# Will this change to a Trainium2 kernel pass its check?

The kernel runs 3 model parts in a row (pe, gru, lumina) on the 8 cores of one Trainium2 chip. It is written with Tile and Bass and kept as a source tree under src/, which a build step joins into one file. The check builds it, runs it in the instruction-level simulator with the race detector on, and compares the outputs with a reference. The source before the change passes.

## The change

~~~diff
--- a/src/gru/section.py
+++ b/src/gru/section.py
@@ -36,8 +36,8 @@
             if step + 1 < c.STEPS:
                 drive.share(nc, a, t, s, step + 1, 1)
                 down_e(nc, a, t, s, e, 7)
-                warm(nc, a, t, 0 if step < 2 else 4)
             recur.turn_state(nc, a, t, k, s, step, "on")
+            warm(nc, a, t, 2 if step < 4 else 0)
         out.last(nc, a, t, s)
         s.dn.wait(nc.sync, 1)
         tk |= l_load.gate_up(nc, t, ins, stream)
--- a/src/pe/attention.py
+++ b/src/pe/attention.py
@@ -6,22 +6,28 @@
 AX = mybir.AxisListType
 BLOCKS = (512, 768, 1024, 0, 256)
 Q, PER = 256, 5
-PAIRS = (0, 4, 6)
+PAIRS = (6, 0, 4)
 AB = ("A", "B")
 FLOOR, UNSAFE = 2.0**-60, 2.0**-58
 def head(h):
     return slice(64 * h, 64 * h + 64)
+def pair_of(n):
+    if n < PER:
+        return (0, 4)[n % 2], n - 2
+    return PAIRS[(n - PER) % 3], n - 3 if n > PER else -1
 def scores(nc, a, t, s, n):
-    b, pair = n // PER, PAIRS[n % 3]
-    s.ex.wait(nc.tensor, n - 2)
+    b, (pair, before) = n // PER, pair_of(n)
+    s.ex.wait(nc.tensor, before + 1)
     if n == 0:
+        s.ro.wait(nc.tensor, 10)
+        s.nq.wait(nc.tensor, 2)
+        s.fr.wait(nc.tensor, 3)
+        s.ht.wait(nc.tensor, 10)
+    if n == 1:
+        s.t1.wait(nc.tensor, 5)
+    if n == PER:
         s.ro.wait(nc.tensor, 12)
         s.nq.wait(nc.tensor, 3)
-        s.ht.wait(nc.tensor, 10)
-        s.fr.wait(nc.tensor, 3)
-    if n == 1:
-        s.t1.wait(nc.tensor, 6)
-    if n == 2:
         s.vv.wait(nc.tensor, 5)
     q = slice(BLOCKS[b], BLOCKS[b] + Q)
     for kt in range(2):
@@ -33,14 +39,15 @@
     s.kb.wait(nc.scalar, 5)
     s.st2.wait(nc.scalar, n + 1)
     s.po.wait(nc.scalar, n - 2)
-    s.ex.up(nc.scalar.activation(t["PT"][:, n % 3, :], a.bank(PAIRS[n % 3], 1024), AF.Exp, bias=t["ksm"][:, 7:8], scale=c.SCALE))
+    s.ex.up(nc.scalar.activation(t["PT"][:, n % 3, :], a.bank(pair_of(n)[0], 1024), AF.Exp, bias=t["ksm"][:, 7:8], scale=c.SCALE))
 def weigh(nc, a, t, s, n):
     b = n // PER
     s.ex.wait(nc.tensor, n + 1)
     if n % PER == 0:
         s.nd.wait(nc.tensor, 2 * b - 2)
-        s.vv.wait(nc.tensor, 5)
         s.nk.wait(nc.tensor, 3)
+        s.nq.wait(nc.tensor, 3 if b else 0)
+    s.vv.wait(nc.tensor, 5 if n == PER - 1 else 4)
     for kt in range(2):
         j = 2 * (n % PER) + kt
         for h in range(2):
@@ -79,11 +86,12 @@
     s.fm.up(v.tensor_reduce(out=t["fm"][0:1, 6:7], in_=row, axis=AX.X, op=ALU.min))
     s.fm.wait(v, 7)
     s.fm.up(v.tensor_scalar(t["flag"][:, :], t["fm"][0:1, 6:7], UNSAFE, None, ALU.is_le))
-def programs(nc, a, t, k, s):
+def programs(nc, a, t, k, s, late):
     steps = PER * len(BLOCKS)
     for n in range(2):
         scores(nc, a, t, s, n)
     for n in range(steps):
+        late(n)
         if n + 2 < steps:
             scores(nc, a, t, s, n + 2)
         exponentials(nc, a, t, s, n)
--- a/src/pe/front.py
+++ b/src/pe/front.py
@@ -4,28 +4,22 @@
 from src.pe import attention, ln_a, load, proj, qkv
 from src.pe import config as c
 PE = """H12 T0 H3 T1 H2 B K0 T2 Q0 V0 T3 V1 x0 y0 c0 c1 c2 T4 c3 c4 c5 T5 K1 Q1 T6 k0 q0 T7 k1 V2 x1 T8 q1 y1 V3 T9
-        K2 V4 k2 Q2 x2 q2 y2"""
-ACT = "T0 W T1 B K0 T2 Q0 D0 V0 T3 V1 D1 c0 c1 c2 T4 y0 c3 c4 c5 T5 K1 Q1 T6 T7 V2 T8 y1 V3 T9 K2 V4 Q2 y2"
+        K2 x2 k2"""
+ACT = "T0 W T1 B K0 T2 Q0 D0 V0 T3 V1 D1 c0 c1 c2 T4 y0 c3 c4 c5 T5 K1 Q1 T6 T7 V2 T8 y1 V3 T9 K2"
 DVE = """S0 G0 S1 N0 G1 A W S2 N1 G2 S3 N2 G3 S4 N3 G4 F0 x0 y0 S5 N4 G5 X0 S6 N5 G6 S7 N6 G7 S8 N7 G8 S9 N8 G9 F1 x1 y1
-         k0 q0 N9 X1 k1 q1 x2 k2 X2 Z y2 q2"""
+         k0 q0 N9 X1 k1 q1 x2 X2 Z k2"""
+LATE = (("V4", "V4", ""), ("Q2", "Q2", "y2"), ("y2 q2", "y2", "q2"))
 UNIT = {"K": lambda g: 2 * g, "Q": lambda g: 2 * g + 1}
 NORM = {"x": "K", "y": "Q"}
 def steps(order):
     for step in order.split():
         yield step[0], int(step[1:] or 0)
 def section(tc, a, t, k, ins, stream):
-    nc = tc.nc
+    nc, tk = tc.nc, {}
     s = Sems(tc, "pf", own="ws fin", pe="bm tr ct pj rt nr pv st2 po fl", act="be ht cd cs qb nq vv ex",
              dve="fr vec st ag hr t1 qc ro sq nk kb cl fm rc nd kl", pool="ve rs wo")
-    done = {}
-    a.used.clear()
-    with tc.tile_critical(name="pe_front", done=done):
-        tk = load.first(nc, t, ins, stream)
-        nc.scalar.preload_act_table_set("natural_log_exp_and_others")
-        tk |= load.second(nc, t, ins, stream, tk)
-        for i in range(c.TILES):
-            ln_a.rstd(nc, t, k, s, i)
-        for op, i in steps(PE):
+    def pe(order):
+        for op, i in steps(order):
             if op == "T":
                 ln_a.transpose(nc, a, t, k, s, i)
             elif op == "B":
@@ -42,7 +36,8 @@
                 qkv.project(nc, a, t, s, UNIT[op](i))
             else:
                 qkv.rotate(nc, a, t, k, s, UNIT[op.upper()](i))
-        for op, i in steps(ACT):
+    def act(order):
+        for op, i in steps(order):
             if op == "D":
                 qkv.duplicate(nc, t, s, stream, tk, i)
             elif op == "W":
@@ -59,7 +54,8 @@
                 qkv.store_norms(nc, a, t, s, 2 * i + 1)
             else:
                 qkv.add_bias(nc, a, t, s, UNIT[op](i))
-        for op, i in steps(DVE):
+    def dve(order):
+        for op, i in steps(order):
             if op == "S":
                 ln_a.stats(nc, t, s, stream, tk, i)
             elif op == "G":
@@ -80,11 +76,25 @@
                 ln_a.scale_weights(nc, t, s, stream, tk, nc.vector, range(3, 8))
             else:
                 qkv.combine(nc, a, t, s, UNIT[op.upper()](i))
-        attention.programs(nc, a, t, k, s)
+    def late(n):
+        for engine, order in zip((pe, act, dve), LATE[n] if n < len(LATE) else ()):
+            engine(order)
+    done = {}
+    a.used.clear()
+    with tc.tile_critical(name="pe_front", done=done):
+        tk.update(load.first(nc, t, ins, stream))
+        nc.scalar.preload_act_table_set("natural_log_exp_and_others")
+        tk.update(load.second(nc, t, ins, stream, tk))
+        for i in range(c.TILES):
+            ln_a.rstd(nc, t, k, s, i)
+        pe(PE)
+        act(ACT)
+        dve(DVE)
+        attention.programs(nc, a, t, k, s, late)
         s.vv.wait(nc.sync, 5)
         s.ro.wait(nc.sync, 12)
         tk["w_down"] = load.down(nc, t, ins, stream, 1)
-        tk |= l_load.modulation(nc, t, ins, stream)
+        tk.update(l_load.modulation(nc, t, ins, stream))
         proj.fold_scale(nc, t, s, stream, tk)
         close(nc, a, s, done, "dve act pe pool")
     return tk
--- a/src/pe/qkv.py
+++ b/src/pe/qkv.py
@@ -3,6 +3,8 @@
 from src.pe import config as c
 AF = mybir.ActivationFunctionType
 ALU = mybir.AluOpType
+def turn_bank(m):
+    return 7 if m == 5 else 4 + m % 2
 def unit(m):
     at, n = c.GROUPS[m // 2]
     return (0 if m % 2 else 1), at, n, ("QA", "QB") if m % 2 else ("KA", "KB")
@@ -53,14 +55,14 @@
     s.qb.wait(nc.tensor, m + 1)
     s.cs.wait(nc.tensor, 6)
     s.t1.wait(nc.tensor, m - 1)
-    s.rt.up(nc.tensor.matmul(a.bank(4 + m % 2, n), lhsT=k.rot, rhs=t["qk0"][:, col, at : at + n], start=True, stop=True))
+    s.rt.up(nc.tensor.matmul(a.bank(turn_bank(m), n), lhsT=k.rot, rhs=t["qk0"][:, col, at : at + n], start=True, stop=True))
 def combine(nc, a, t, s, m):
     col, at, n, names = unit(m)
     cols = slice(at, at + n)
     q, tmp = t["qk0"][:, col, cols], t["rope_tmp"][:, m % 2, 0:n]
     s.cs.wait(nc.vector, 6)
     s.rt.wait(nc.vector, m + 1)
-    s.t1.up(nc.vector.tensor_tensor(out=tmp, in0=a.bank(4 + m % 2, n), in1=t["sinT"][:, cols], op=ALU.mult))
+    s.t1.up(nc.vector.tensor_tensor(out=tmp, in0=a.bank(turn_bank(m), n), in1=t["sinT"][:, cols], op=ALU.mult))
     s.qc.up(nc.vector.tensor_tensor(out=q, in0=q, in1=t["cosT"][:, cols], op=ALU.mult))
     s.qc.wait(nc.vector, m + 1)
     for h, name in enumerate(names):
~~~

## Review

Nothing has been printed yet besides the change itself, which changes the PSUM pairs of the attention score steps, the PSUM bank of turn 5 and the warm calls. What does the unchanged attention.py do in scores, exponentials, weigh and the normalisation that follows?

~~~text
$ cat -n src/pe/attention.py | sed -n '1,80p'
1	from concourse import mybir
2	from src.common import attend
3	from src.pe import config as c
4	AF = mybir.ActivationFunctionType
5	ALU = mybir.AluOpType
6	AX = mybir.AxisListType
7	BLOCKS = (512, 768, 1024, 0, 256)
8	Q, PER = 256, 5
9	PAIRS = (0, 4, 6)
10	AB = ("A", "B")
11	FLOOR, UNSAFE = 2.0**-60, 2.0**-58
12	def head(h):
13	    return slice(64 * h, 64 * h + 64)
14	def scores(nc, a, t, s, n):
15	    b, pair = n // PER, PAIRS[n % 3]
16	    s.ex.wait(nc.tensor, n - 2)
17	    if n == 0:
18	        s.ro.wait(nc.tensor, 12)
19	        s.nq.wait(nc.tensor, 3)
20	        s.ht.wait(nc.tensor, 10)
21	        s.fr.wait(nc.tensor, 3)
22	    if n == 1:
23	        s.t1.wait(nc.tensor, 6)
24	    if n == 2:
25	        s.vv.wait(nc.tensor, 5)
26	    q = slice(BLOCKS[b], BLOCKS[b] + Q)
27	    for kt in range(2):
28	        j = 2 * (n % PER) + kt
29	        for h, x in enumerate(AB):
30	            last = nc.tensor.matmul(a.bank(pair + h, Q, at=Q * kt), lhsT=t["K" + x][:, 128 * j : 128 * j + 128], rhs=t["Q" + x][:, q], start=True, stop=True)
31	    s.st2.up(last)
32	def exponentials(nc, a, t, s, n):
33	    s.kb.wait(nc.scalar, 5)
34	    s.st2.wait(nc.scalar, n + 1)
35	    s.po.wait(nc.scalar, n - 2)
36	    s.ex.up(nc.scalar.activation(t["PT"][:, n % 3, :], a.bank(PAIRS[n % 3], 1024), AF.Exp, bias=t["ksm"][:, 7:8], scale=c.SCALE))
37	def weigh(nc, a, t, s, n):
38	    b = n // PER
39	    s.ex.wait(nc.tensor, n + 1)
40	    if n % PER == 0:
41	        s.nd.wait(nc.tensor, 2 * b - 2)
42	        s.vv.wait(nc.tensor, 5)
43	        s.nk.wait(nc.tensor, 3)
44	    for kt in range(2):
45	        j = 2 * (n % PER) + kt
46	        for h in range(2):
47	            last = nc.tensor.matmul(a.bank(2 + b % 2, Q, at=Q * h), lhsT=t["V"][:, j, 64 * h : 64 * h + 128], rhs=t["PT"][:, n % 3, 512 * h + Q * kt : 512 * h + Q * kt + Q],
48	                                    start=j == 0 and h == 0, stop=j == c.TILES - 1, skip_group_check=True)
49	    s.po.up(last)
50	def slots(t, b, h):
51	    at = BLOCKS[b]
52	    if at < c.FIRST:
53	        return t["send_e"][head(h), at // 64 : at // 64 + 4, :], lambda x: x.rearrange("p (r i) -> p r i", r=4)
54	    step = (at - c.FIRST) // 128
55	    out = t["send_g"][head(h), :, :].rearrange("p r (t i) -> p t r i", t=6)[:, step : step + 2, :, :]
56	    return out, lambda x: x.rearrange("p (t r i) -> p t r i", t=2, r=8)
57	def divide(nc, a, t, s, b):
58	    v, bank = nc.vector, 2 + b % 2
59	    s.po.wait(v, PER * b + PER)
60	    cl, rc = t["cl"][:, b % 2, :], t["rc"][:, b % 2, :]
61	    for h in range(2):
62	        s.cl.up(v.tensor_scalar(cl[head(h)], a.bank(bank, Q, rows=head(1 - h), at=Q * h), FLOOR, None, ALU.max))
63	    s.cl.wait(v, 2 * b + 2)
64	    s.fm.up(v.tensor_reduce(out=t["fm"][:, b : b + 1], in_=cl, axis=AX.X, op=ALU.min))
65	    s.rc.up(v.reciprocal(rc, cl))
66	    s.rc.wait(v, b + 1)
67	    for h in range(2):
68	        out, cut = slots(t, b, h)
69	        s.nd.up(attend.weigh(nc, out, cut(a.bank(bank, Q, rows=head(h), at=Q * h)), cut(rc[head(h)])))
70	def report(nc, a, t, k, s):
71	    v = nc.vector
72	    s.fm.wait(v, 5)
73	    s.fm.up(v.tensor_reduce(out=t["fm"][:, 5:6], in_=t["fm"][:, 0:5], axis=AX.X, op=ALU.min))
74	    s.fm.wait(nc.tensor, 6)
75	    s.ex.wait(nc.tensor, PER * len(BLOCKS))
76	    row = a.bank(0, 128, rows=slice(0, 1))
77	    s.fl.up(nc.tensor.matmul(row, lhsT=t["fm"][:, 5:6], rhs=k.ident32[:, :], start=True, stop=True))
78	    s.fl.wait(v, 1)
79	    s.fm.up(v.tensor_reduce(out=t["fm"][0:1, 6:7], in_=row, axis=AX.X, op=ALU.min))
80	    s.fm.wait(v, 7)
~~~

That listing gave scores, exponentials, weigh, divide and report up to line 80, with weigh using bank 2 + b % 2. What does the loop in programs do after line 80, in which order are the steps issued?

~~~text
$ cat -n src/pe/attention.py | sed -n '80,110p'
80	    s.fm.wait(v, 7)
81	    s.fm.up(v.tensor_scalar(t["flag"][:, :], t["fm"][0:1, 6:7], UNSAFE, None, ALU.is_le))
82	def programs(nc, a, t, k, s):
83	    steps = PER * len(BLOCKS)
84	    for n in range(2):
85	        scores(nc, a, t, s, n)
86	    for n in range(steps):
87	        if n + 2 < steps:
88	            scores(nc, a, t, s, n + 2)
89	        exponentials(nc, a, t, s, n)
90	        weigh(nc, a, t, s, n)
91	        if n % PER == PER - 1:
92	            divide(nc, a, t, s, n // PER)
93	            if n // PER == 1:
94	                k.late(nc, s)
95	    report(nc, a, t, k, s)
~~~

The lines of attention.py up to 80 showed the scores and weigh steps and their waits. What do the operations named in PE, ACT and DVE of front.py call, and in which order are they emitted in the unchanged source?

~~~text
$ cat -n src/pe/front.py | sed -n '1,80p'
1	from src.common.sems import Sems, close
2	from src.common.warm import warm
3	from src.lumina import load as l_load
4	from src.pe import attention, ln_a, load, proj, qkv
5	from src.pe import config as c
6	PE = """H12 T0 H3 T1 H2 B K0 T2 Q0 V0 T3 V1 x0 y0 c0 c1 c2 T4 c3 c4 c5 T5 K1 Q1 T6 k0 q0 T7 k1 V2 x1 T8 q1 y1 V3 T9
7	        K2 V4 k2 Q2 x2 q2 y2"""
8	ACT = "T0 W T1 B K0 T2 Q0 D0 V0 T3 V1 D1 c0 c1 c2 T4 y0 c3 c4 c5 T5 K1 Q1 T6 T7 V2 T8 y1 V3 T9 K2 V4 Q2 y2"
9	DVE = """S0 G0 S1 N0 G1 A W S2 N1 G2 S3 N2 G3 S4 N3 G4 F0 x0 y0 S5 N4 G5 X0 S6 N5 G6 S7 N6 G7 S8 N7 G8 S9 N8 G9 F1 x1 y1
10	         k0 q0 N9 X1 k1 q1 x2 k2 X2 Z y2 q2"""
11	UNIT = {"K": lambda g: 2 * g, "Q": lambda g: 2 * g + 1}
12	NORM = {"x": "K", "y": "Q"}
13	def steps(order):
14	    for step in order.split():
15	        yield step[0], int(step[1:] or 0)
16	def section(tc, a, t, k, ins, stream):
17	    nc = tc.nc
18	    s = Sems(tc, "pf", own="ws fin", pe="bm tr ct pj rt nr pv st2 po fl", act="be ht cd cs qb nq vv ex",
19	             dve="fr vec st ag hr t1 qc ro sq nk kb cl fm rc nd kl", pool="ve rs wo")
20	    done = {}
21	    a.used.clear()
22	    with tc.tile_critical(name="pe_front", done=done):
23	        tk = load.first(nc, t, ins, stream)
24	        nc.scalar.preload_act_table_set("natural_log_exp_and_others")
25	        tk |= load.second(nc, t, ins, stream, tk)
26	        for i in range(c.TILES):
27	            ln_a.rstd(nc, t, k, s, i)
28	        for op, i in steps(PE):
29	            if op == "T":
30	                ln_a.transpose(nc, a, t, k, s, i)
31	            elif op == "B":
32	                ln_a.biases(nc, a, t, s, stream, tk)
33	            elif op == "H":
34	                warm(nc, a, t, i, 7)
35	            elif op in "xy":
36	                qkv.norms(nc, a, t, k, s, UNIT[NORM[op]](i))
37	            elif op == "c":
38	                qkv.table_block(nc, a, t, k, s, i)
39	            elif op == "V":
40	                qkv.values(nc, a, t, s, i)
41	            elif op in "KQ":
42	                qkv.project(nc, a, t, s, UNIT[op](i))
43	            else:
44	                qkv.rotate(nc, a, t, k, s, UNIT[op.upper()](i))
45	        for op, i in steps(ACT):
46	            if op == "D":
47	                qkv.duplicate(nc, t, s, stream, tk, i)
48	            elif op == "W":
49	                ln_a.scale_weights(nc, t, s, stream, tk, nc.scalar, range(3))
50	            elif op == "T":
51	                ln_a.evacuate(nc, a, t, s, i)
52	            elif op == "B":
53	                ln_a.store_biases(nc, a, t, s, stream, tk)
54	            elif op == "c":
55	                qkv.store_block(nc, a, t, s, i)
56	            elif op == "V":
57	                qkv.store_values(nc, a, t, s, i)
58	            elif op == "y":
59	                qkv.store_norms(nc, a, t, s, 2 * i + 1)
60	            else:
61	                qkv.add_bias(nc, a, t, s, UNIT[op](i))
62	        for op, i in steps(DVE):
63	            if op == "S":
64	                ln_a.stats(nc, t, s, stream, tk, i)
65	            elif op == "G":
66	                ln_a.aggregate(nc, t, s, i)
67	            elif op == "N":
68	                ln_a.normalize(nc, t, s, i)
69	            elif op in "xy":
70	                qkv.square(nc, t, s, UNIT[NORM[op]](i))
71	            elif op == "X":
72	                qkv.store_norms(nc, a, t, s, 2 * i)
73	            elif op == "F":
74	                qkv.frame(nc, t, s, i)
75	            elif op == "Z":
76	                qkv.key_bound(nc, t, s)
77	            elif op == "A":
78	                ln_a.gain(nc, t, s, stream, tk)
79	            elif op == "W":
80	                ln_a.scale_weights(nc, t, s, stream, tk, nc.vector, range(3, 8))
~~~

The lines of attention.py up to 80 showed that scores reads KA, KB, QA and QB and writes PSUM pairs. What do the functions of qkv.py wait for, write and increment, and which banks do they use?

~~~text
$ cat -n src/pe/qkv.py | sed -n '1,80p'
1	from concourse import mybir
2	from src.common import rope
3	from src.pe import config as c
4	AF = mybir.ActivationFunctionType
5	ALU = mybir.AluOpType
6	def unit(m):
7	    at, n = c.GROUPS[m // 2]
8	    return (0 if m % 2 else 1), at, n, ("QA", "QB") if m % 2 else ("KA", "KB")
9	def frame(nc, t, s, part):
10	    for name, half in ((("QA", 64), ("QB", 0)), (("KA", 64), ("KB", 0)))[part]:
11	        last = nc.vector.memset(t[name][half : half + 64, :], 0.0)
12	    s.fr.up(last)
13	    if part:
14	        s.fr.wait(nc.vector, 2)
15	        for name, row in (("KA", 64), ("KB", 0)):
16	            last = nc.vector.memset(t[name][row : row + 1, :], 1.0)
17	        s.fr.up(last)
18	def duplicate(nc, t, s, stream, tk, j):
19	    for ticket in tk["cs"][3 * j : 3 * j + 3]:
20	        stream.need(nc.scalar, ticket)
21	    for h in range(2):
22	        s.cd.up(rope.duplicate(nc, t["csrow"], t["csdup"], c.TILES, j, h))
23	def block(x):
24	    return x // 3, *((0, 4, 0), (512, 4, 4), (1024, 2, 8))[x % 3]
25	def table_block(nc, a, t, k, s, x):
26	    j, at, w, tile = block(x)
27	    s.cd.wait(nc.tensor, 2 * j + 2)
28	    s.cs.wait(nc.tensor, x - 1)
29	    for n in range(w):
30	        last = rope.transpose(nc, t["csdup"], j, tile + n, w, n, k.ident, a.bank(4 + x % 2, 128 * w))
31	    s.ct.up(last)
32	def store_block(nc, a, t, s, x):
33	    j, at, w, _ = block(x)
34	    s.ct.wait(nc.scalar, x + 1)
35	    s.cs.up(nc.scalar.copy(t[("cosT", "sinT")[j]][:, at : at + 128 * w], a.bank(4 + x % 2, 128 * w)))
36	def project(nc, a, t, s, m):
37	    col, at, n, _ = unit(m)
38	    s.ws.wait(nc.tensor, 8)
39	    s.ht.wait(nc.tensor, (at + n) // 128)
40	    s.nk.wait(nc.tensor, (m - 2) // 2 + 1 if m > 1 and m % 2 == 0 else 0)
41	    s.nq.wait(nc.tensor, (m - 2) // 2 + 1 if m > 1 and m % 2 else 0)
42	    ps = a.bank(2 + m % 2, n)
43	    for ch in range(c.K):
44	        last = nc.tensor.matmul(ps, lhsT=t["wqkv"][:, col, ch, :], rhs=t["hT"][:, ch, at : at + n], start=ch == 0, stop=ch == c.K - 1)
45	    s.pj.up(last)
46	def add_bias(nc, a, t, s, m):
47	    col, at, n, _ = unit(m)
48	    s.be.wait(nc.scalar, 2)
49	    s.pj.wait(nc.scalar, m + 1)
50	    s.qb.up(nc.scalar.activation(t["qk0"][:, col, at : at + n], a.bank(2 + m % 2, n), AF.Identity, bias=t["beff"][:, col : col + 1]))
51	def rotate(nc, a, t, k, s, m):
52	    col, at, n, _ = unit(m)
53	    s.qb.wait(nc.tensor, m + 1)
54	    s.cs.wait(nc.tensor, 6)
55	    s.t1.wait(nc.tensor, m - 1)
56	    s.rt.up(nc.tensor.matmul(a.bank(4 + m % 2, n), lhsT=k.rot, rhs=t["qk0"][:, col, at : at + n], start=True, stop=True))
57	def combine(nc, a, t, s, m):
58	    col, at, n, names = unit(m)
59	    cols = slice(at, at + n)
60	    q, tmp = t["qk0"][:, col, cols], t["rope_tmp"][:, m % 2, 0:n]
61	    s.cs.wait(nc.vector, 6)
62	    s.rt.wait(nc.vector, m + 1)
63	    s.t1.up(nc.vector.tensor_tensor(out=tmp, in0=a.bank(4 + m % 2, n), in1=t["sinT"][:, cols], op=ALU.mult))
64	    s.qc.up(nc.vector.tensor_tensor(out=q, in0=q, in1=t["cosT"][:, cols], op=ALU.mult))
65	    s.qc.wait(nc.vector, m + 1)
66	    for h, name in enumerate(names):
67	        rows = slice(64 * h, 64 * h + 64)
68	        s.ro.up(nc.vector.tensor_tensor(out=t[name][rows, cols], in0=q[rows], in1=tmp[rows], op=ALU.add))
69	MARGIN = 1 + 1 / 64
70	def square(nc, t, s, m):
71	    col, at, n, _ = unit(m)
72	    q = t["qk0"][:, col, at : at + n]
73	    s.qb.wait(nc.vector, m + 1)
74	    s.nr.wait(nc.vector, m - 1)
75	    s.sq.up(nc.vector.tensor_tensor(out=t[f"sq{m % 2}"][:, 0:n], in0=q, in1=q, op=ALU.mult))
76	def norms(nc, a, t, k, s, m):
77	    col, _, n, _ = unit(m)
78	    s.sq.wait(nc.tensor, m + 1)
79	    rhs = t[f"sq{m % 2}"][:, 0:n]
80	    if col:
~~~

Those lines showed rotate and combine on bank 4 + m % 2 and project on bank 2 + m % 2 guarded by nk and nq. Which banks, counts and waits do norms, store_norms, values, store_values and key_bound use?

~~~text
$ cat -n src/pe/qkv.py | sed -n '66,145p'
66	    for h, name in enumerate(names):
67	        rows = slice(64 * h, 64 * h + 64)
68	        s.ro.up(nc.vector.tensor_tensor(out=t[name][rows, cols], in0=q[rows], in1=tmp[rows], op=ALU.add))
69	MARGIN = 1 + 1 / 64
70	def square(nc, t, s, m):
71	    col, at, n, _ = unit(m)
72	    q = t["qk0"][:, col, at : at + n]
73	    s.qb.wait(nc.vector, m + 1)
74	    s.nr.wait(nc.vector, m - 1)
75	    s.sq.up(nc.vector.tensor_tensor(out=t[f"sq{m % 2}"][:, 0:n], in0=q, in1=q, op=ALU.mult))
76	def norms(nc, a, t, k, s, m):
77	    col, _, n, _ = unit(m)
78	    s.sq.wait(nc.tensor, m + 1)
79	    rhs = t[f"sq{m % 2}"][:, 0:n]
80	    if col:
81	        last = nc.tensor.matmul(a.bank(2 + m % 2, n), lhsT=k.head_mean, rhs=rhs, start=True, stop=True)
82	    else:
83	        for h in range(2):
84	            row = slice(64 - 64 * h, 65 - 64 * h)
85	            last = nc.tensor.matmul(a.bank(2 + m % 2, n, rows=row), lhsT=k.head_mean[:, 64 * h : 64 * h + 1], rhs=rhs, start=True, stop=True)
86	    s.nr.up(last)
87	def store_norms(nc, a, t, s, m):
88	    col, at, n, names = unit(m)
89	    if col:
90	        s.nr.wait(nc.vector, m + 1)
91	        s.nk.up(nc.vector.tensor_reduce(out=t["ksm"][:, m // 2 : m // 2 + 1], in_=a.bank(2 + m % 2, n), axis=mybir.AxisListType.X, op=ALU.max))
92	    else:
93	        s.nr.wait(nc.scalar, m + 1)
94	        s.fr.wait(nc.scalar, 1)
95	        for h, name in enumerate(names):
96	            row = slice(64 - 64 * h, 65 - 64 * h)
97	            last = nc.scalar.activation(t[name][row, at : at + n], a.bank(2 + m % 2, n, rows=row), AF.Copy, scale=-c.HEAD / 2 * MARGIN)
98	        s.nq.up(last)
99	def key_bound(nc, t, s):
100	    v, x = nc.vector, t["ksm"]
101	    s.nk.wait(v, 3)
102	    s.kb.up(v.tensor_reduce(out=x[:, 4:5], in_=x[:, 0:3], axis=mybir.AxisListType.X, op=ALU.max))
103	    s.kb.wait(v, 1)
104	    for h in range(2):
105	        s.kb.up(v.tensor_copy(x[64 * h : 64 * h + 64, 5:6], x[64 - 64 * h : 128 - 64 * h, 4:5]))
106	    s.kb.wait(v, 3)
107	    s.kb.up(v.tensor_tensor(out=x[:, 6:7], in0=x[:, 4:5], in1=x[:, 5:6], op=ALU.max))
108	    s.kb.wait(v, 4)
109	    s.kb.up(v.tensor_scalar(x[:, 7:8], x[:, 6:7], -c.SCALE * c.HEAD / 2 * MARGIN, None, ALU.mult))
110	def values(nc, a, t, s, v):
111	    s.ws.wait(nc.tensor, 8)
112	    s.ht.wait(nc.tensor, 2 * v + 2)
113	    s.be.wait(nc.tensor, 3)
114	    s.vv.wait(nc.tensor, v - 1)
115	    for i in range(2):
116	        ps = a.bank(6 + v % 2, 128, at=128 * i)
117	        for ch in range(c.K):
118	            nc.tensor.matmul(ps, lhsT=t["hT"][:, ch, 128 * (2 * v + i) : 128 * (2 * v + i) + 128], rhs=t["wqkv"][:, 2, ch, :], start=ch == 0, stop=False)
119	        last = nc.tensor.matmul(ps, lhsT=t["ones"][0:1, :], rhs=t["bvrow"][:, :], start=False, stop=True)
120	    s.pv.up(last)
121	def store_values(nc, a, t, s, v):
122	    s.pv.wait(nc.scalar, v + 1)
123	    out = t["V"][:, 2 * v : 2 * v + 2, :].rearrange("p n (x d) -> p n x d", x=3)[:, :, 0::2, :]
124	    s.vv.up(nc.scalar.copy(out, a.bank(6 + v % 2, 256).rearrange("p (n x d) -> p n x d", n=2, x=2)))
~~~

The front.py lines up to 80 named Sems without its body. What do wait and up in src/common do with counts below one?

~~~text
$ grep -rnE . src/common/sems.py
1:ENGINES = {"pe": "tensor", "act": "scalar", "dve": "vector", "pool": "gpsimd"}
2:class Sem:
3:    def __init__(self, tc, name):
4:        self.sem = tc.alloc_semaphore(name)
5:        self.n = self.base = 0
6:        self.seen = {}
7:    def rebase(self):
8:        self.base = self.n
9:        return self
10:    def count(self):
11:        return self.n - self.base
12:    def up(self, inst, by=1):
13:        inst.then_inc(self.sem, by)
14:        self.n += by
15:        return self.count()
16:    def wait(self, engine, value):
17:        key = str(engine.engine)
18:        value += self.base
19:        if value > self.base and value > self.seen.get(key, 0):
20:            engine.wait_ge(self.sem, value)
21:            self.seen[key] = value
22:class Sems:
23:    banks = {}
24:    def __init__(self, tc, section, own="", **by_engine):
25:        for name in own.split():
26:            setattr(self, name, Sem(tc, f"{section}_{name}"))
27:        for engine, names in by_engine.items():
28:            bank = self.banks.setdefault((id(tc), engine), [])
29:            for i, name in enumerate(names.split()):
30:                if i == len(bank):
31:                    bank.append(Sem(tc, f"{engine}_{i}"))
32:                assert not hasattr(self, name), name
33:                setattr(self, name, bank[i].rebase())
34:def close(nc, a, s, done, engines, early=(), dram=()):
35:    for sem, names in early:
36:        done[(sem.sem, sem.n)] = a.whole(*names)
37:    for e in engines.split():
38:        s.fin.up(getattr(nc, ENGINES[e]).drain(fusable=True))
39:    done[(s.fin.sem, s.fin.n)] = a.touched(*[n for _, names in early for n in names]) + list(dram)
~~~

The lines showed that Sem.wait drops a wait already seen. Hazards so far: scores(6) overwriting pair 0 while exponentials(4) reads it, since pair_of(6) names step 3 but pair_of(4) is pair 0; bank 7 in turn 5 and bank 3 in Q2. The hazard on pair 0 lies in PSUM, and the printed lines so far do not say whether the detector covers PSUM. Which files in lib/concourse mention a race check or detector?

~~~text
$ grep -rnE '[Rr]ace.?(detect|check|cond)|data race|semaphore race' lib/concourse
(library or docs, not printed)
~~~

Whether the pair 0 hazard is reported depends on the detector, which the grep placed in lib/concourse/race_detector.pyi. Does that detector cover PSUM?

~~~text
$ cat -n lib/concourse/race_detector.pyi | sed -n '1,80p'
(library or docs, not printed)
~~~

The printed attention lines use a.bank(pair, 1024) and a.bank(pair + h, Q, at). How does the bank method place a bank in PSUM, so that pair 0 covers banks 0 and 1?

~~~text
$ grep -rnE 'def bank|def bank_bf|PSUM|psum|BANK' src/common
src/common/arena.py:8:BANK = 512
src/common/arena.py:22:        self.pairs = [nc.alloc_psum_tensor(f"banks{2 * i}{2 * i + 1}", [128, 2 * BANK], F32) for i in range(4)]
src/common/arena.py:35:    def bank(self, i, cols=BANK, rows=slice(0, 128), at=0):
src/common/arena.py:36:        start = BANK * (i % 2) + at
src/common/arena.py:37:        assert start + cols <= 2 * BANK
src/common/arena.py:40:    def bank_bf(self, i, cols=2 * BANK, rows=slice(0, 128), at=0):
~~~

Pair 0 holds banks 0 and 1. The change shows w_down loaded behind vv 5 and ro 12. Open is what w_down lies over, since Q2, y2 and q2 now run later. Where are w_down, sq1, qk0, rope_tmp and PT placed?

~~~text
$ grep -rnE '"(w_down|sq0|sq1|qk0|rope_tmp|PT|hT|wqkv|ksm|cosT|sinT|bvrow)"|w_down.*:|sq[01]' src
src/main.py:6:    return cols | vecs | {"gru_h0": (MESH, None), "lumina_w_down": (MESH, None)}
src/pe/mlp.py:27:        stream.need(nc.tensor, tk["w_down"][m // 4])
src/pe/mlp.py:28:        last = nc.tensor.matmul(a.bank(2 + n, rows=slice(0, 96)), lhsT=t["hid"][:, m, 0:96], rhs=t["w_down"][:, m, 512 * n : 512 * n + 512], start=i == 0, stop=i == M - 1)
src/pe/mlp.py:33:        last = nc.tensor.matmul(a.bank(6, rows=slice(64 * n, 64 * n + 64)), lhsT=t["hid"][:, m, 96:160], rhs=t["w_down"][:, m, 512 * n : 512 * n + 512], start=i == 0, stop=i == M - 1)
src/pe/front.py:86:        tk["w_down"] = load.down(nc, t, ins, stream, 1)
src/pe/attention_true_max.py:34:        p = t["PT"][:, n % 3, :]
src/pe/plan.py:4:    "hT": ("A", 20480, (128, 8, 1280), BF),
src/pe/plan.py:6:    "wqkv": ("A", 47104, (128, 3, 8, 128), BF),
src/pe/plan.py:10:    "qk0": ("A", 57344, (128, 2, 1280), BF),
src/pe/plan.py:12:    "w_down": ("A", 0, (128, 32, 1024), BF),
src/pe/plan.py:25:    "ksm": ("D", 3776, (128, 8), F32),
src/pe/plan.py:29:    "cosT": ("D", 4096, (128, 1280), BF),
src/pe/plan.py:30:    "sinT": ("D", 6656, (128, 1280), BF),
src/pe/plan.py:36:    "bvrow": ("D", 18176, (1, 128), BF),
src/pe/plan.py:38:    "sq0": ("D", 25600, (128, 512), BF),
src/pe/plan.py:39:    "sq1": ("D", 26624, (128, 512), BF),
src/pe/plan.py:40:    "rope_tmp": ("D", 32768, (128, 2, 512), BF),
src/pe/plan.py:41:    "PT": ("D", 19456, (128, 3, 1024), BF),
src/pe/ln_a.py:28:    s.be.up(nc.scalar.copy(t["bvrow"][:, :], a.bank(1, 128, rows=slice(0, 1), at=64)))
src/pe/ln_a.py:34:        out, w, g = t["wqkv"][:, :, ch, :], t["wraw"][:, :, ch, :], t["gain"][:, ch : ch + 1]
src/pe/ln_a.py:65:    s.ht.up(nc.scalar.copy(t["hT"][:, :, 128 * i : 128 * i + 128], ps))
src/pe/attention.py:36:    s.ex.up(nc.scalar.activation(t["PT"][:, n % 3, :], a.bank(PAIRS[n % 3], 1024), AF.Exp, bias=t["ksm"][:, 7:8], scale=c.SCALE))
src/pe/attention.py:47:            last = nc.tensor.matmul(a.bank(2 + b % 2, Q, at=Q * h), lhsT=t["V"][:, j, 64 * h : 64 * h + 128], rhs=t["PT"][:, n % 3, 512 * h + Q * kt : 512 * h + Q * kt + Q],
src/pe/back.py:48:        tk["w_down"] = load.down(nc, t, ins, stream, 0) + tk["w_down"]
src/pe/load.py:46:    return [stream.load(nc.sync, t["w_down"][:, 4 * m : 4 * m + 4, :], w[:, 4 * m : 4 * m + 4, :]) for m in range(4 * part, 4 * part + 4)]
src/pe/qkv.py:35:    s.cs.up(nc.scalar.copy(t[("cosT", "sinT")[j]][:, at : at + 128 * w], a.bank(4 + x % 2, 128 * w)))
src/pe/qkv.py:44:        last = nc.tensor.matmul(ps, lhsT=t["wqkv"][:, col, ch, :], rhs=t["hT"][:, ch, at : at + n], start=ch == 0, stop=ch == c.K - 1)
src/pe/qkv.py:50:    s.qb.up(nc.scalar.activation(t["qk0"][:, col, at : at + n], a.bank(2 + m % 2, n), AF.Identity, bias=t["beff"][:, col : col + 1]))
src/pe/qkv.py:56:    s.rt.up(nc.tensor.matmul(a.bank(4 + m % 2, n), lhsT=k.rot, rhs=t["qk0"][:, col, at : at + n], start=True, stop=True))
src/pe/qkv.py:60:    q, tmp = t["qk0"][:, col, cols], t["rope_tmp"][:, m % 2, 0:n]
src/pe/qkv.py:63:    s.t1.up(nc.vector.tensor_tensor(out=tmp, in0=a.bank(4 + m % 2, n), in1=t["sinT"][:, cols], op=ALU.mult))
src/pe/qkv.py:64:    s.qc.up(nc.vector.tensor_tensor(out=q, in0=q, in1=t["cosT"][:, cols], op=ALU.mult))
src/pe/qkv.py:72:    q = t["qk0"][:, col, at : at + n]
src/pe/qkv.py:91:        s.nk.up(nc.vector.tensor_reduce(out=t["ksm"][:, m // 2 : m // 2 + 1], in_=a.bank(2 + m % 2, n), axis=mybir.AxisListType.X, op=ALU.max))
src/pe/qkv.py:100:    v, x = nc.vector, t["ksm"]
src/pe/qkv.py:118:            nc.tensor.matmul(ps, lhsT=t["hT"][:, ch, 128 * (2 * v + i) : 128 * (2 * v + i) + 128], rhs=t["wqkv"][:, 2, ch, :], start=ch == 0, stop=False)
src/pe/qkv.py:119:        last = nc.tensor.matmul(ps, lhsT=t["ones"][0:1, :], rhs=t["bvrow"][:, :], start=False, stop=True)
src/lumina/mlp.py:26:    for ticket in tk["lw_down"]:
src/lumina/mlp.py:30:        last = nc.tensor.matmul(a.bank(3 * u + n), lhsT=t["lhid"][:, m, 128 * u : 128 * u + 128], rhs=t["lw_down"][:, m, 512 * n : 512 * n + 512], start=m == 0, stop=m == 3)
src/lumina/plan.py:30:    "lw_down": ("C", 0, (128, 4, 1536), BF),
(41 lines in all)
~~~

Those lines put PT at D 19456 with 3 x 1024 two-byte values, so it ends at 25600 where sq0 starts, and w_down at A 0. sq1, rope_tmp and bvrow now live beside the first attention steps. Which other tiles of src/pe/plan.py lie in D there, such as cl, rc, fm or V, and which lie in A?

~~~text
$ cat -n src/pe/plan.py | sed -n '1,70p'
1	from src.common.arena import BF, F32, I32
2	PLAN = {
3	    "x": ("A", 0, (128, 10, 1024), BF),
4	    "hT": ("A", 20480, (128, 8, 1280), BF),
5	    "wraw": ("A", 40960, (128, 3, 8, 128), BF),
6	    "wqkv": ("A", 47104, (128, 3, 8, 128), BF),
7	    "hrow0": ("A", 53248, (128, 1024), BF),
8	    "hrow1": ("A", 55296, (128, 1024), BF),
9	    "hrow2": ("D", 30720, (128, 1024), BF),
10	    "qk0": ("A", 57344, (128, 2, 1280), BF),
11	    "csrow": ("A", 62464, (128, 2, 10, 32), BF),
12	    "w_down": ("A", 0, (128, 32, 1024), BF),
13	    "w_up0": ("B", 0, (128, 8, 2048), BF),
14	    "w_up1": ("B", 32768, (128, 8, 2048), BF),
15	    "w_o": ("C", 0, (128, 8, 1024), BF),
16	    "csdup": ("D", 19456, (128, 2, 10, 128), BF),
17	    "vec": ("D", 3136, (128, 48), F32),
18	    "gain": ("D", 3328, (128, 8), F32),
19	    "bqk": ("D", 3872, (128, 2), BF),
20	    "gb_a": ("D", 3424, (128, 2, 8), BF),
21	    "mv": ("D", 3456, (128, 16, 2), F32),
22	    "rs": ("D", 3584, (128, 16), F32),
23	    "beff": ("D", 3648, (128, 4), F32),
24	    "raw": ("D", 3680, (128, 2, 12), F32),
25	    "ksm": ("D", 3776, (128, 8), F32),
26	    "fm": ("D", 3808, (128, 8), F32),
27	    "flag": ("D", 3840, (1, 1), I32),
28	    "fmx": ("D", 2912, (128, 2, 3), F32),
29	    "cosT": ("D", 4096, (128, 1280), BF),
30	    "sinT": ("D", 6656, (128, 1280), BF),
31	    "QA": ("D", 9216, (128, 1280), BF),
32	    "QB": ("D", 11776, (128, 1280), BF),
33	    "KA": ("D", 28160, (128, 1280), BF),
34	    "KB": ("D", 61440, (128, 1280), BF),
35	    "V": ("D", 14336, (128, 10, 192), BF),
36	    "bvrow": ("D", 18176, (1, 128), BF),
37	    "bvraw": ("D", 18432, (1, 128), BF),
38	    "sq0": ("D", 25600, (128, 512), BF),
39	    "sq1": ("D", 26624, (128, 512), BF),
40	    "rope_tmp": ("D", 32768, (128, 2, 512), BF),
41	    "PT": ("D", 19456, (128, 3, 1024), BF),
42	    "nmx": ("D", 27648, (128, 10, 2), BF),
43	    "rc": ("D", 30720, (128, 2, 256), F32),
44	    "cl": ("D", 32768, (128, 2, 256), F32),
45	    "send_g": ("D", 34816, (128, 8, 96), BF),
46	    "send_e": ("D", 36352, (128, 8, 64), BF),
47	    "recv_g": ("D", 37376, (128, 8, 96), BF),
48	    "recv_e": ("D", 38912, (128, 8, 64), BF),
49	    "xo_g": ("D", 39936, (96, 1024), BF),
50	    "xo_e": ("D", 41984, (128, 512), BF),
51	    "bc_g": ("D", 43008, (128, 4, 1024), BF),
52	    "bc_e": ("D", 51200, (128, 4, 512), BF),
53	    "xb_g": ("D", 55296, (96, 1024), F32),
54	    "xb_e": ("D", 59392, (128, 512), F32),
55	    "h2T": ("D", 61440, (128, 8, 160), BF),
56	    "ones": ("D", 64000, (128, 128), BF),
57	    "vrow": ("D", 64256, (48, 128), BF),
58	    "hid": ("D", 4096, (128, 32, 160), BF),
59	    "bb_g": ("D", 19456, (96, 1024), F32),
60	    "bb_e": ("D", 23552, (128, 512), F32),
61	    "h2_g": ("D", 25600, (96, 1024), BF),
62	    "h2_e": ("D", 27648, (128, 512), BF),
63	    "y_g": ("D", 28672, (96, 1024), BF),
64	    "y_e": ("D", 30720, (128, 512), BF),
65	}
~~~

plan.py shows PT at D 19456 to 25600, below sq0 and sq1, and cl over rope_tmp, where the vector engine last writes rope_tmp in q2 and writes cl in divide, after q2 in its order; w_down waits for vv 5 and ro 12. The hazard left is scores(6) against exponentials(4) on banks 0 and 1. Does the run report that unordered pair as a race?

## Verdict

1. The change starts attention on two pairs (0, 4), moves V4, Q2, y2 and q2 between its steps, and puts turn 5 on bank 7.
2. Bank 7: values(3) is read by vv 4, which weigh(0) awaits before rotate(5); scores(5) awaits ro 12 and vv 5 before pair 6. Closed.
3. Bank 3: project(5) awaits nq 2; scores(5) and weigh(5) await nq 3. Closed.
4. Queues: tensor order V4, scores 2, weigh 0, Q2, scores 3, weigh 1, y2, q2 meets scalar V4, exp 0, Q2, exp 1, y2, exp 2 and vector y2, q2 with no cycle.
5. Memory: PT ends at D 25600, where sq0 begins; cl lies over rope_tmp, but divide(0) awaits po 5, which weigh(4) raises after scores(5) has awaited ro 12, the last add of q2. w_down awaits vv 5 and ro 12. Closed.
6. Weightiest: pair_of(4) is (0, 2) and pair_of(6) is (0, 3). Before, step n awaited ex n - 2, the last user of its pair. Now scores(6) awaits ex 4, which is exponentials(3); the last reader of banks 0 and 1 is exponentials(4), ex 5. On the tensor engine scores(6) stands before weigh(4), the first to await ex 5, and weigh(3) ahead of it awaits ex 4. Nothing orders the overwrite after the read, so it fires as a race in PSUM, which PsumBankConflict in race_detector.pyi covers.

Forecast: data race.

## The check

~~~text
tile_stack_pe_gru_lumina.py: 47 modules, 2103 lines
E   concourse.bass_interp.WorkerRaceCondition: Worker process crashed during simulation: 1 (exit code 1), 2 (exit code 1), 3 (exit code 1), 4 (exit code 1), 5 (exit code 1), 6 (exit code 1), 7 (exit code 1), 8 (exit code 1)
E   Worker 1 raised bass_rust.PsumBankConflict: PSUM bank conflict (core 0): PE WRITE(banks01) and the earlier Activation READ(banks01) both use PSUM bank 0, partitions 0-31, and nothing orders them: the earlier instruction is Activation instruction #48 and engine PE is only synchronized with Activation instructions through #47. Two engines may not access one 2048-byte PSUM bank within the same 32-partition quadrant at the same time, reads included and whether or not their bytes overlap (here partitions 0-127 on Activation and 0-127 on PE): the bank is one single-ported RAM per partition and the hardware does not arbitrate. On trn2 the NEFF runs to completion and NRT reports TRAINIUM_NC_ERROR_TYPE_PSUM_COLLISION (NRT_EXEC_COMPLETED_WITH_ERR, code 1004), a colliding read can return corrupted data and a colliding Activation or DVE write is mostly dropped; measured for every pairing of a PE write, an Activation read or write and a DVE read or write in one block, clean across quadrants and across banks. Order the two with a semaphore wait, or put them on different banks. (neuron-cc's sch
E   Prior Instruction I-1063 : ACT Activation wait:S[pe_8]>=2 out=[dt.bfloat16@timed_kernel/PT_146_set+1024:[[3072, 128], [1, 1024]]] in=[dt.float32@banks01_set:[[1024, 128], [1, 1024]], dt.float32@timed_kernel/ksm_130_set+7:[[8, 128], [1, 1]], 0.125, 0] func=ActivationFunctionType.Exp  update:S[act_7]++1 layer=timed_kernel
E   Current Instruction I-1057 :  PE Matmult out=[dt.float32@banks01_set:[[1024, 128], [1, 256]]] in=[dt.bfloat16@timed_kernel/QA_136_set+768:[[1280, 128], [1, 256]], dt.bfloat16@timed_kernel/KA_138_set+256:[[1280, 128], [1, 128]]] start_tensor_calc=True stop_tensor_calc=True tile_size=(128, 128) tile_position=(0, 0)  layer=timed_kernel
E   Prior READ AP: PhysicalAccessPattern(ap=[[1024, 128], [1, 1024]], offset=0, dtype=dt.float32, dynamic_ap_info=None, memref='banks01', memsetref='banks01_set', shape_register=None, bass_ap=None)
E   Current WRITE AP: PhysicalAccessPattern(ap=[[1024, 128], [1, 256]], offset=0, dtype=dt.float32, dynamic_ap_info=None, memref='banks01', memsetref='banks01_set', shape_register=None, bass_ap=None)
E   Prior Instruction Traceback:
E     File "test_sim_stack_pe_gru_lumina.py", line 1161, in test_tile_stack_pe_gru_lumina
E       _rtest()
E     File "test_sim_stack_pe_gru_lumina.py", line 867, in test_tile_stack_pe_gru_lumina
E       _ret = tile_stack_pe_gru_lumina_kernel(tc, ins, outs)
E     File "src/main.py:8, in tile_stack_pe_gru_lumina_kernel
E       schedule__run(tc, ins, outs)
E     File "src/schedule.py:35, in schedule__run
E       tk = common_exchange__scatter(tc, [(t["recv_g"][:, :, :], t["send_g"][:, :, :]), (t["recv_e"][:, :, :], t["send_e"][:, :, :])], body=before_mix)
E     File "src/common/exchange.py:6, in common_exchange__scatter
E       made = body()
E     File "src/schedule.py:30, in before_mix
E       tk = pe_front__section(tc, a, t, k, ins, stream)
E     File "src/pe/front.py:93, in pe_front__section
E       pe_attention__programs(nc, a, t, k, s, late)
E     File "src/pe/attention.py:97, in pe_attention__programs
E       pe_attention__exponentials(nc, a, t, s, n)
E     File "src/pe/attention.py:42, in pe_attention__exponentials
E       s.ex.up(nc.scalar.activation(t["PT"][:, n % 3, :], a.bank(pe_attention__pair_of(n)[0], 1024), pe_attention__AF.Exp, bias=t["ksm"][:, 7:8], scale=pe_config__SCALE))
E   Current Instruction Traceback:
E     File "test_sim_stack_pe_gru_lumina.py", line 1161, in test_tile_stack_pe_gru_lumina
E       _rtest()
E     File "test_sim_stack_pe_gru_lumina.py", line 867, in test_tile_stack_pe_gru_lumina
E       _ret = tile_stack_pe_gru_lumina_kernel(tc, ins, outs)
E     File "src/main.py:8, in tile_stack_pe_gru_lumina_kernel
E       schedule__run(tc, ins, outs)
E     File "src/schedule.py:35, in schedule__run
E       tk = common_exchange__scatter(tc, [(t["recv_g"][:, :, :], t["send_g"][:, :, :]), (t["recv_e"][:, :, :], t["send_e"][:, :, :])], body=before_mix)
E     File "src/common/exchange.py:6, in common_exchange__scatter
E       made = body()
E     File "src/schedule.py:30, in before_mix
E       tk = pe_front__section(tc, a, t, k, ins, stream)
E     File "src/pe/front.py:93, in pe_front__section
E       pe_attention__programs(nc, a, t, k, s, late)
...
E       pe_attention__scores(nc, a, t, s, n + 2)
E     File "src/pe/attention.py:36, in pe_attention__scores
E       last = nc.tensor.matmul(a.bank(pair + h, pe_attention__Q, at=pe_attention__Q * kt), lhsT=t["K" + x][:, 128 * j : 128 * j + 128], rhs=t["Q" + x][:, q], start=True, stop=True)
E   (The other workers' errors are in this exception's `raised`, and on stderr.)
1 failed
~~~

## Finding the cause

The run answered yes: the matmul of scores writes banks01 while the exponential of scalar instruction 48 reads it, with the tensor engine only synchronized through 47. Which lines of src/ use PAIRS or pair_of?

~~~text
$ grep -rnE 'PAIRS|pair_of|pair = |attention\.' src
src/pe/front.py:93:        attention.programs(nc, a, t, k, s, late)
src/pe/attention_true_max.py:4:from src.pe.attention import AB, BLOCKS, PAIRS, PER, Q, head, slots
src/pe/attention_true_max.py:29:        pair = PAIRS[n % 3]
src/pe/attention.py:9:PAIRS = (6, 0, 4)
src/pe/attention.py:14:def pair_of(n):
src/pe/attention.py:17:    return PAIRS[(n - PER) % 3], n - 3 if n > PER else -1
src/pe/attention.py:19:    b, (pair, before) = n // PER, pair_of(n)
src/pe/attention.py:42:    s.ex.up(nc.scalar.activation(t["PT"][:, n % 3, :], a.bank(pair_of(n)[0], 1024), AF.Exp, bias=t["ksm"][:, 7:8], scale=c.SCALE))
src/lumina/sections.py:17:            attention.score(nc, a, t, s, u, hs)
src/lumina/sections.py:18:        attention.turn_maxima(nc, a, t, k, s)
src/lumina/sections.py:20:            attention.scores(nc, a, t, s, h)
src/lumina/sections.py:22:            attention.weigh(nc, a, t, s, h)
src/lumina/sections.py:30:            attention.exponentials(nc, a, t, s, i)
src/lumina/sections.py:31:        attention.invert(nc, a, t, s)
src/lumina/sections.py:43:            attention.maxima(nc, a, t, s, u, hs, n)
src/lumina/sections.py:44:        attention.store_maxima(nc, a, t, s)
src/lumina/sections.py:45:        attention.divide(nc, a, t, s)
~~~

Besides attention.py, src/pe/attention_true_max.py imports PAIRS and picks PAIRS[n % 3] at line 29. How does that fallback order its accesses to the pairs, so that a reordered PAIRS stays safe there?

~~~text
$ cat -n src/pe/attention_true_max.py | sed -n '1,60p'
1	from concourse import mybir
2	from src.common import attend
3	from src.pe import config as c
4	from src.pe.attention import AB, BLOCKS, PAIRS, PER, Q, head, slots
5	AF = mybir.ActivationFunctionType
6	CHUNKS = ((0, 512), (512, 512), (1024, 256))
7	def again(tc, a, t, k):
8	    with tc.If(tc.nc.values_load(t["flag"][0:1, 0:1], min_val=0, max_val=1) != 0, preferred_fallthrough_block=False):
9	        for b in range(len(BLOCKS)):
10	            maxima(tc.nc, a, t, k, b)
11	            block(tc.nc, a, t, b)
12	def maxima(nc, a, t, k, b):
13	    for i in range(2):
14	        at = BLOCKS[b] + 128 * i
15	        for h, x in enumerate(AB):
16	            for j, (key, w) in enumerate(CHUNKS):
17	                ps = a.bank(h, w)
18	                nc.tensor.matmul(ps, lhsT=t["Q" + x][head(h), at : at + 128], rhs=t["K" + x][head(h), key : key + w], start=True, stop=True)
19	                attend.maxima(nc, ps, t["fmx"][:, h, j : j + 1])
20	        attend.negate(nc, t["fmx"][:, :, :], t["nmx"][:, i, :])
21	        for h, x in enumerate(AB):
22	            row = slice(64 - 64 * h, 65 - 64 * h)
23	            ps = a.bank_bf(4 + h, 128, rows=row)
24	            nc.tensor.transpose(ps, t["nmx"][:, i, h : h + 1], k.ident)
25	            nc.vector.tensor_copy(t["Q" + x][row, at : at + 128], ps)
26	def block(nc, a, t, b):
27	    q, bank = slice(BLOCKS[b], BLOCKS[b] + Q), 2 + b % 2
28	    for n in range(PER):
29	        pair = PAIRS[n % 3]
30	        for kt in range(2):
31	            j = 2 * n + kt
32	            for h, x in enumerate(AB):
33	                nc.tensor.matmul(a.bank(pair + h, Q, at=Q * kt), lhsT=t["K" + x][:, 128 * j : 128 * j + 128], rhs=t["Q" + x][:, q], start=True, stop=True)
34	        p = t["PT"][:, n % 3, :]
35	        nc.scalar.activation(p, a.bank(pair, 1024), AF.Exp, scale=c.SCALE)
36	        for kt in range(2):
37	            j = 2 * n + kt
38	            for h in range(2):
39	                nc.tensor.matmul(a.bank(bank, Q, at=Q * h), lhsT=t["V"][:, j, 64 * h : 64 * h + 128], rhs=p[:, 512 * h + Q * kt : 512 * h + Q * kt + Q],
40	                                 start=j == 0 and h == 0, stop=j == c.TILES - 1, skip_group_check=True)
41	    for h in range(2):
42	        rc = t["rc"][head(h), 0, :]
43	        nc.vector.reciprocal(rc, a.bank(bank, Q, rows=head(1 - h), at=Q * h))
44	        out, cut = slots(t, b, h)
45	        attend.weigh(nc, out, cut(a.bank(bank, Q, rows=head(h), at=Q * h)), cut(rc))
~~~

The fallback picks pairs 0, 4 and 6 in the order of PAIRS inside tc.If, with no counted waits of its own; no count in it depends on the order of PAIRS. The cause is the second and third entries of PAIRS. Does the order (6, 4, 0) give scores(6) and scores(7) the last readers that pair_of names, and does the kernel then pass?

The message names a tensor matmul of scores that writes banks01 while the exponential of scalar instruction 48 reads banks01; the tensor engine is synchronized only through 47. The operands identify the pair: the matmul reads QA at column 768, which is BLOCKS[1], and KA at 256, which is step 6 with kt 0; the read waits for pe_8 at 2, the po count n - 2 of step 4. In the first block pair_of gives steps 3 and 4 the pairs 4 and 0. The change made PAIRS (6, 0, 4), so step 6 takes pair 0 and names step 3 as its reader, so scores(6) awaits ex 4, although step 4 read pair 0 and raises ex to 5. Step 7 takes pair 4 and names step 4, although step 3 read that pair.

~~~diff
--- a/src/pe/attention.py
+++ b/src/pe/attention.py
@@ -6,7 +6,7 @@
 AX = mybir.AxisListType
 BLOCKS = (512, 768, 1024, 0, 256)
 Q, PER = 256, 5
-PAIRS = (6, 0, 4)
+PAIRS = (6, 4, 0)
 AB = ("A", "B")
 FLOOR, UNSAFE = 2.0**-60, 2.0**-58
 def head(h):
~~~

The kernel likely passes. Step 6 now takes pair 4, read last by step 3 and covered by ex 4; step 7 takes pair 0, read last by step 4 and covered by ex 5. Later steps repeat every three, so n - 3 stays the last reader of the same pair.

~~~text
tile_stack_pe_gru_lumina.py: 47 modules, 2103 lines
Relative error of output 0 in the simulator: 3.132e-03
Relative error of output 1 in the simulator: 4.552e-03
Relative error of output 2 in the simulator: 4.995e-03
1 passed
~~~

## Why

In src/pe/attention.py the change gives steps 3 and 4 the pairs 4 and 0, and PAIRS = (6, 0, 4) then gives step 6 pair 0. pair_of names step 3 for it, so scores(6) awaits ex at 4, while exponentials(4), the last reader of pair 0, raises ex to 5; weigh(4), which awaits 5, stands behind scores(6). The run reported PsumBankConflict: a PE write to banks01 against an Activation read by instruction #48, with PE synchronized only through #47. With PAIRS = (6, 4, 0) as the one edit, the kernel passed.

In the source before the change and the version that passed, the ex count awaited by scores covered the last exponential that had read the step's pair, wherever an earlier step had used it; in the failing version it was one short for step 6.

Read before the verdict: src/pe/attention.py:1-80, src/pe/attention.py:80-110, src/pe/front.py:1-80, src/pe/qkv.py:1-80, src/pe/qkv.py:66-145, lib/concourse/race_detector.pyi:1-80, src/pe/plan.py:1-70.
